# Will this change to a Trainium2 kernel pass its check?

The kernel runs 3 model parts in a row (falcon3, mt5d, qwen306) on the 8 cores of one Trainium2 chip. It is written with Tile and Bass and kept as a source tree under src/, which a build step joins into one file. The check builds it, runs it in the instruction-level simulator with the race detector on, and compares the outputs with a reference. The source before the change passes.

## The change

~~~diff
--- a/src/common/consts.py
+++ b/src/common/consts.py
@@ -52,7 +52,7 @@
         self.rows_in = b.close()
     def load_core(self, k):
         b = k.batch[2]
-        b.load(self.core, self.core[:], self.table[ds(k.pool.partition_id(), 1), :, :].rearrange("c p n -> (c p) n"))
+        b.load(self.core, self.core[:], self.table[ds(k.rank, 1), :, :].rearrange("c p n -> (c p) n"))
         self.core_in = b.close()
     def make(self, k):
         line, g, v = k.G, k.pool, k.dve
--- a/src/common/exchange.py
+++ b/src/common/exchange.py
@@ -13,14 +13,19 @@
         self.block = k.tc.collective(replica_groups=[list(range(8))], sems=sems, shared_outs=shared)
         self.cc = self.block.__enter__()
         self.free = list(self.cc.sems)
-    def send(self, dst, src, block, **pattern):
+    def send(self, dst, src, late, **pattern):
         sem = self.free.pop(0)
-        inc = self.cc.remote_dma_broadcast_einops(dst, src, remote_sem=sem, **pattern)
+        arrival = sem, self.cc.remote_dma_broadcast_einops(dst, src, remote_sem=sem, **pattern), dst
+        if late:
+            return arrival
+        self.arrive(arrival)
+    def arrive(self, arrival, block=False):
+        sem, inc, dst = arrival
         self.cc.wait_inc(sem, inc, acquire=[dst], block_collective=block)
-    def gather(self, dst, src, pattern, block=False):
-        self.send(dst, src, block, repeat=pattern)
-    def scatter(self, dst, src, pattern, block=False):
-        self.send(dst, src, block, rearrange=pattern)
+    def gather(self, dst, src, pattern, late=False):
+        return self.send(dst, src, late, repeat=pattern)
+    def scatter(self, dst, src, pattern):
+        self.send(dst, src, False, rearrange=pattern)
     def to_first(self, dst, slot, src):
         sem = self.free.pop(0)
         for arm in self.tc.SwitchCoreId([mybir.EngineType.Pool], n=ARMS):
--- a/src/falcon3/ffn.py
+++ b/src/falcon3/ffn.py
@@ -13,14 +13,14 @@
         k.P.wait(*rows)
         rows.append(norms.across(k, p.rbc[:, 128 * t:128 * t + 128], p.small[:, 12 + t:13 + t], p.diag2, k.bank[7], t, p.factors_in))
     return rows
-def gate_up(k, m, group, which=(0, 1)):
+def gate_up(k, m, t, group, which=(0, 1)):
     p = k.f
     for i in which:
         w = (p.gate, p.up)[i][group]
-        out = k.bank[m][:, 256 * i:256 * i + 256].rearrange("p (t n) -> p t n", n=128)
+        out = k.bank[m][:, 256 * i + 128 * t:256 * i + 128 * t + 128]
         for j in range(4 * group, 4 * group + 4):
-            x = p.x1_all[:, :, j // 2, 128 * (j % 2):128 * (j % 2) + 128]
-            mm = k.pe.matmul(out, w[:, j % 4, 128 * m:128 * m + 128], x, start=i == 0 and j == 0, stop=j == 15, skip_group_check=True)
+            mm = k.pe.matmul(out, w[:, j % 4, 128 * m:128 * m + 128], p.x1_all[t][:, j // 2, 128 * (j % 2):128 * (j % 2) + 128],
+                             start=i == 0 and j == 0 and t == 0, stop=j == 15, skip_group_check=True)
     return mm
 def unit(k, m, full):
     p = k.f
@@ -36,25 +36,32 @@
     p = k.f
     k.V.wait(act_in)
     return k.V.up(k.dve.tensor_tensor(p.hid[:, m, :], p.act[m % 2][:], p.glu[m % 2][:, 1, :], ALU.mult))
-def run(k, behind):
+def start(k, t):
+    p = k.f
+    k.P.wait(*p.ffn_in[0])
+    for m in range(7):
+        mm = gate_up(k, m, t, 0)
+    k.P.up(mm)
+def finish(k, behind):
     p, acts = k.f, []
     p.hid_in, p.bank_free = [], {}
-    for group in range(2):
-        for i in range(2):
-            k.P.wait(p.ffn_in[group][i])
-            for m in range(7):
-                gate_up(k, m, group, (i,))
-        if group == 0:
-            factor_columns(k)
+    factor_columns(k)
+    for i in range(2):
+        k.P.wait(p.ffn_in[1][i])
+        for m in range(7):
+            for t in range(2):
+                gate_up(k, m, t, 1, (i,))
     p.rows = factor_rows(k)
     behind()
     k.P.wait(*p.rows)
     for group in range(2):
-        gate_up(k, 7, group)
+        for t in range(2):
+            gate_up(k, 7, t, group)
     for group in (2, 3):
         k.P.wait(*p.ffn_in[group])
         for m in range(8):
-            mm = gate_up(k, m, group)
+            gate_up(k, m, 0, group)
+            mm = gate_up(k, m, 1, group)
             if group == 3:
                 acts.append(unit(k, m, k.P.up(mm)))
                 if m:
--- a/src/falcon3/front.py
+++ b/src/falcon3/front.py
@@ -1,6 +1,6 @@
 from src.common import norms
 from src.common.arena import BF16
-from src.common.kernel import ACT, ALU, ds
+from src.common.kernel import ACT, ALU
 from src.common.warm import warm
 from src.falcon3.config import DIM
 def transpose_x(k):
@@ -28,9 +28,10 @@
 def own_x(k):
     p = k.f
     b = k.bank[3].bitcast(BF16)
+    k.P.wait(k.c.core_in)
     for m in range(2):
         for t in range(2):
-            full = k.pe.transpose(b[:, 256 * m + 128 * t:256 * m + 128 * t + 128], p.x_rows[:, t, ds(k.rank * 256 + m, 128, 2)], k.c.ident[:])
+            full = k.pe.transpose(b[:, 256 * m + 128 * t:256 * m + 128 * t + 128], p.x_own[:, t, m::2], k.c.ident[:])
     k.A.wait(k.P.up(full))
     p.own_done = k.A.up(k.act.copy(p.x_ownT[:], b[:, 0:512].rearrange("p (m n) -> p m n", m=2)))
 def token_factors(k):
--- a/src/falcon3/load.py
+++ b/src/falcon3/load.py
@@ -1,7 +1,11 @@
+from src.common.kernel import ds
 def x(k):
     p = k.f
     src = k.ins["falcon3_x"].rearrange("(t p) d -> p t d", p=128)
     p.x_in = [k.w.load(p.x_rows, p.x_rows[:, t, :], src[:, t, :]) for t in range(2)]
+def own_x(k):
+    src = k.ins["falcon3_x"].rearrange("(t p) d -> p t d", p=128)
+    k.batch[2].load(k.f.x_own, k.f.x_own[:], src[:, :, ds(k.rank * 256, 256)])
 def paired(k, tensor, name, lo, hi):
     src = k.ins[name].rearrange("(c p m) n -> p c (m n)", p=128, m=2)
     dst = tensor.rearrange("p (c m) n -> p c (m n)", m=2)
--- a/src/falcon3/plan.py
+++ b/src/falcon3/plan.py
@@ -15,7 +15,7 @@
         self.down = a.region("C").take("f_down", [128, 8, 2048], BF16, (F_FRONT, M_QKV))
         E = a.region("E")
         self.mix_all = [E.take(f"f_mix_all{t}", [128, 8, 256], BF16, (F_ATT, F_WO2)) for t in range(2)]
-        self.x1_all = E.take("f_x1_all", [128, 2, 8, 256], BF16, (F_WO, F_FFN2))
+        self.x1_all = [E.take(f"f_x1_all{t}", [128, 8, 256], BF16, (F_WO, F_FFN2)) for t in range(2)]
         self.x1_own = E.take("f_x1_own", [128, 8, 64], BF16, (F_WO2, M_SELF))
         self.ssq_all = E.take("f_ssq_all", [8, 256], F32, (F_WO, F_FFN))
         E = a.region("E", 0)
@@ -45,6 +45,7 @@
         T = a.region("S", 17, 4)
         self.p = [T.take(f"f_p{t}", [128, 256], BF16, (F_ATT, F_ATT)) for t in range(2)]
         self.pT = [T.take(f"f_pT{t}", [128, 2, 128], BF16, (F_ATT, F_ATT)) for t in range(2)]
+        self.x_own = a.region("S", 19).take("f_x_own", [128, 2, 256], BF16, EARLY)
         self.hid = a.region("S", 0).take("f_hid", [128, 8, 256], BF16, (F_FFN, M_QKV))
         self.act = [a.region("S", 4 + 3 * t).take(f"f_act{t}", [128, 256], F32, (F_FFN, F_FFN2)) for t in range(2)]
         self.glu = [a.region("S", 16 + 2 * t).take(f"f_glu{t}", [128, 2, 256], F32, (F_FFN, F_FFN2)) for t in range(2)]
--- a/src/falcon3/wo.py
+++ b/src/falcon3/wo.py
@@ -36,7 +36,7 @@
             last = k.pool.tensor_copy(dst[:, m, s:s + n // w, at:at + w], src)
     k.G.up(last)
 def send(k, t):
-    k.x.gather(k.f.x1_all[:, t], k.f.x1g[t][:], "R p f -> S p R f")
+    k.x.gather(k.f.x1_all[t][:], k.f.x1g[t][:], "R p f -> S p R f")
 def send_squares(k):
     k.x.gather(k.f.ssq_all[:], k.f.ssq[:], "R p f -> S (R p) f")
 def send_residual(k):
--- a/src/mt5d/load.py
+++ b/src/mt5d/load.py
@@ -13,14 +13,15 @@
     p.w_in["mem"] = [k.w.load(p.mem, p.mem[:, 0, :], ins["mt5d_mem"][0:128, :]),
                      k.w.load(p.mem, p.mem[0:32, 1, :], ins["mt5d_mem"][128:160, :])]
     paired(k, "wck", "w_ck")
+def values(k):
     paired(k, "wcv", "w_cv")
 def first(k, names):
     for n in names:
         paired(k, "w" + n, "w_" + n, 3)
 def second(k):
     plain(k, "wo", "w_o", 3)
+    paired(k, "wcq", "w_cq", 3)
 def third(k):
-    paired(k, "wcq", "w_cq", 3)
     plain(k, "wco", "w_co", 3)
     paired(k, "gate", "w_gate")
     paired(k, "up", "w_up")
--- a/src/mt5d/memory.py
+++ b/src/mt5d/memory.py
@@ -10,7 +10,7 @@
             full = k.pe.transpose(b[:, n * j:n * j + n], p.mem[0:n, t, pairs(j)], c.ident[0:n, 0:n])
         line.wait(k.P.up(full))
         p.memT_in.append(line.up(copy(p.memT[:, :, 128 * t:128 * t + n], b[:, 0:6 * n].rearrange("p (j n) -> p j n", j=6))))
-def project(k):
+def project_keys(k):
     p = k.m
     k.P.wait(*p.memT_in, *p.w_in["wck"])
     b = k.bank[6]
@@ -20,6 +20,8 @@
                              start=m == 0 and j == 0, stop=j == 5, skip_group_check=True)
     k.V.wait(k.P.up(mm))
     k.V.up(k.dve.tensor_copy(p.ck[:], b[:, 0:480].rearrange("p (m n) -> p m n", m=3)))
+def project_values(k):
+    p = k.m
     k.P.wait(*p.w_in["wcv"])
     for t, n, dst, bank in ((0, 128, p.cv, 7), (1, 32, p.cv2, 5)):
         b = k.bank[bank]
@@ -27,9 +29,11 @@
             mm = k.pe.matmul(b[0:n, 0:384], p.memT[:, j, 128 * t:128 * t + n], p.wcv[:, j, :], start=j == 0, stop=j == 5)
         k.A.wait(k.P.up(mm))
         k.A.up(k.act.copy(dst[:], b[0:n, 0:384]))
-def send(k):
+def send_keys(k):
     p = k.m
     k.x.gather(p.ck_all[:], p.ck[:].rearrange("p m n -> p (m n)"), "R p f -> S p R f")
+def send_values(k):
+    p = k.m
     k.x.gather(p.cv_all[:], p.cv[:], "R p f -> S p R f")
     for u in range(2):
         k.x.gather(p.cv_tail[u][:], p.cv2[16 * u:16 * u + 16, :], "R p f -> S (R p) f")
--- a/src/mt5d/plan.py
+++ b/src/mt5d/plan.py
@@ -4,19 +4,18 @@
     def __init__(self, a):
         self.w_in = {}
         D = a.region("D")
-        early = (F_FRONT, F_ATT)
-        self.mem = D.take("m_mem", [128, 2, 768], BF16, early)
-        self.memT = D.take("m_memT", [128, 6, 160], BF16, early)
-        self.wck = D.take("m_wck", [128, 6, 384], BF16, early)
-        self.wcv = D.take("m_wcv", [128, 6, 384], BF16, early)
+        self.mem = D.take("m_mem", [128, 2, 768], BF16, (F_FRONT, F_ATT))
+        self.wck = D.take("m_wck", [128, 6, 384], BF16, (F_FRONT, F_ATT))
+        self.memT = D.take("m_memT", [128, 6, 160], BF16, (F_FRONT, M_QKV))
+        self.wcv = D.take("m_wcv", [128, 6, 384], BF16, (F_FFN, M_QKV))
         X = a.region("X")
-        self.ck = X.take("m_ck", [128, 3, 160], BF16, (F_ATT, F_FFN2))
-        self.cv = X.take("m_cv", [128, 384], BF16, (F_ATT, F_FFN2))
-        self.cv2 = X.take("m_cv2", [32, 384], BF16, (F_ATT, F_FFN2))
-        D = a.region("D")
-        self.ck_all = D.take("m_ck_all", [128, 8, 480], BF16, (F_FFN, M_CROSS))
-        self.cv_all = D.take("m_cv_all", [128, 8, 384], BF16, (F_FFN, M_CROSS))
-        self.cv_tail = [D.take(f"m_cv_tail{u}", [128, 384], BF16, (F_FFN, M_CROSS)) for u in range(2)]
+        self.ck = X.take("m_ck", [128, 3, 160], BF16, (F_ATT, M_SELF))
+        self.cv = X.take("m_cv", [128, 384], BF16, (M_QKV, M_SELF))
+        self.cv2 = X.take("m_cv2", [32, 384], BF16, (M_QKV, M_SELF))
+        self.ck_all = a.region("D").take("m_ck_all", [128, 8, 480], BF16, (M_QKV, M_CROSS))
+        C = a.region("C")
+        self.cv_all = C.take("m_cv_all", [128, 8, 384], BF16, (M_SELF, M_CROSS))
+        self.cv_tail = [C.take(f"m_cv_tail{u}", [128, 384], BF16, (M_SELF, M_CROSS)) for u in range(2)]
         A = a.region("A")
         for n, last in (("wq", M_QKV), ("wk", M_QKV), ("wv", M_QKV), ("wo", M_MID), ("wcq", M_MID)):
             setattr(self, n, A.take("m_" + n, [128, 6, 768], BF16, (F_FFN, last)))
--- a/src/mt5d/qkv.py
+++ b/src/mt5d/qkv.py
@@ -1,5 +1,6 @@
 from src.common.kernel import ACT, ALU
 from src.common.products import columns, plain
+from src.mt5d import memory
 def begin(k, y0):
     p = k.m
     src = k.f.y0T[:, 0:6, :]
@@ -34,8 +35,9 @@
 def send(k):
     p = k.m
     k.x.gather(p.k_all[:], p.k[:].rearrange("p i n -> p (i n)"), "R p f -> S p R f")
-    for u in range(2):
-        k.x.gather(p.v_all[u][:], p.v[12 * u:12 * u + 12, :], "R p f -> S (R p) f")
+    last = [k.x.gather(p.v_all[u][:], p.v[12 * u:12 * u + 12, :], "R p f -> S (R p) f", late=u == 1) for u in range(2)][1]
+    memory.send_keys(k)
+    k.x.arrive(last, block=True)
 def query(k, name, bank, factor=None, sums=None):
     p = k.m
     w = getattr(p, name)
--- a/src/qwen306/plan.py
+++ b/src/qwen306/plan.py
@@ -7,9 +7,8 @@
         self.v_past = B.take("q_v_past", [128, 16, 4, 128], BF16, (F_FFN2 + 1, Q_ATT))
         self.k_rows = B.take("q_k_rows", [128, 16, 4, 128], BF16, (F_FFN2 + 1, Q_QKV))
         self.kT = a.region("C", 16).take("q_kT", [128, 16, 512], BF16, (M_SELF, Q_ATT))
-        C = a.region("C")
-        self.gate = C.take("q_gate", [128, 8, 384], BF16, (M_SELF, Q_FFN))
-        self.up = C.take("q_up", [128, 8, 384], BF16, (M_SELF, Q_FFN))
+        self.gate = a.region("C", 8).take("q_gate", [128, 8, 384], BF16, (M_SELF, Q_FFN))
+        self.up = a.region("D", 7.5).take("q_up", [128, 8, 384], BF16, (M_SELF, Q_FFN))
         self.sum1 = a.region("X").take("q_sum1", [128, 8, 128], BF16, (M_CO, Q_OUT))
         self.sum2 = a.region("B0", 29.5).take("q_sum2", [128, 8, 128], BF16, (M_CO, Q_OUT))
         A = a.region("A")
--- a/src/schedule.py
+++ b/src/schedule.py
@@ -14,16 +14,19 @@
     p = k.f
     with Section(k):
         tables(k, LN_EXP)
-        k.rank = k.pe.partition_id()
         load.x(k)
         k.c.make(k)
         load.gain(k)
         load.turn_rows(k)
         k.c.load(k)
+        k.rank = k.pool.partition_id()
+        load.own_x(k)
         k.c.load_core(k)
         load.qkv(k)
+        k.w.depth = 6
         m_load.memory(k)
         load.wo(k)
+        load.gate_up(k, 0, "gate")
         k.c.make_rest(k)
         front.run(k, attention.start)
         front.own_x(k)
@@ -35,12 +38,13 @@
     attention.send(k, 1)
     with Section(k):
         memory.turn(k)
-        memory.project(k)
+        memory.project_keys(k)
+        warm(k, 4, 6)
     for t in range(2):
         with Section(k):
             if t == 0:
                 k.w.hold_sent(p.mix[1])
-                load.gate_up(k, 0, "gate")
+                load.gate_up(k, 0, "up")
             wo.run(k, t)
         wo.send(k, t)
     with Section(k):
@@ -51,12 +55,17 @@
     wo.send_residual(k)
     with Section(k):
         k.w.hold_sent(p.x1g[1])
-        load.gate_up(k, 0, "up")
-        for group in (1, 2, 3):
+        k.w.depth = 4
+        m_load.values(k)
+        load.gate_up(k, 1)
+        ffn.start(k, 0)
+    with Section(k):
+        ffn.start(k, 1)
+        for group in (2, 3):
             load.gate_up(k, group)
         load.down(k)
-        m_load.first(k, "k")
-        ffn.run(k, lambda: tables(k, SILU))
+        m_load.first(k, "kv")
+        ffn.finish(k, lambda: tables(k, SILU))
         down.first(k)
         down.product(k, (4, 5))
     down.send(k, 0)
@@ -64,7 +73,7 @@
     p = k.m
     with Section(k):
         k.w.hold_sent(k.f.part[0])
-        m_load.first(k, "vq")
+        m_load.first(k, "q")
         m_load.second(k)
         down.product(k, range(6, 13))
     with Section(k):
@@ -77,13 +86,14 @@
     with Section(k):
         qkv.keys_values(k, factor)
     qkv.send(k)
-    memory.send(k)
     with Section(k):
-        k.w.hold_sent(p.k)
+        memory.project_values(k)
+        qkv.query(k, "wq", 4, factor)
+        warm(k, 4, 6)
+    memory.send_values(k)
+    with Section(k):
+        k.w.hold_sent(p.ck)
         m_load.third(k)
-        qkv.query(k, "wq", 4, factor)
-        warm(k, 7, 6)
-    with Section(k):
         q_load.keys(k, 0, 8)
         q_load.front(k)
         m_attention.first(k)
@@ -110,7 +120,6 @@
         reduce.add_up(k, 1, 4, k.A)
         k.turner.run(k, 7, (5, 6, 7))
     with Section(k):
-        q_load.rest(k)
         m_ffn.run(k)
     m_ffn.send(k)
 def qwen306(k):
@@ -125,6 +134,8 @@
         reduce.rows(k, (4, 6))
     reduce.send(k)
     with Section(k):
+        k.w.hold_sent(k.m.part)
+        q_load.rest(k)
         q_qkv.take_x(k, 4)
         warm(k, 7, 4)
         q_qkv.turn(k, *q_qkv.project(k, 5))
@@ -166,7 +177,7 @@
     m.norm = Columns(k, m_config.TILES, m_config.COLS, m_config.DIM, m.sq, m.hg, m.r)
     q.norm = Columns(k, q_config.TILES, q_config.SEQ, q_config.DIM, q.sq, q.hg, q.r)
     k.turner = cache.Turner(k)
-    into = (*f.mix_all, f.x1_all, f.ssq_all, f.x1_own, *f.part_in, m.k_all, *m.v_all, m.ck_all, m.cv_all, *m.cv_tail, m.h_all, m.part_in, m.next_in, q.sum1, q.sum2)
+    into = (*f.mix_all, *f.x1_all, f.ssq_all, f.x1_own, *f.part_in, m.k_all, *m.v_all, m.ck_all, m.cv_all, *m.cv_tail, m.h_all, m.part_in, m.next_in, q.sum1, q.sum2)
     k.x = Exchange(k, 23, [t[:] for t in into] + [t[:, :] for t in (k.y0_all, k.y1_all)])
     with tc.manual_schedule():
         falcon3(k)
~~~

## Review

The diff moves loads, splits memory.project into keys and values, and reorders sends in src/schedule.py. From the top of that file: in which section, relative to which other work, do memory.project and memory.send stand?

~~~text
$ cat -n src/schedule.py | sed -n '1,80p'
1	from src.common.consts import Consts
2	from src.common.exchange import Exchange
3	from src.common.kernel import Kernel
4	from src.common.lines import Section
5	from src.common.norms import Columns
6	from src.common.warm import warm
7	from src.falcon3 import attention, down, ffn, front, load, plan, reduce, wo
8	from src.mt5d import attention as m_attention, config as m_config, cross, ffn as m_ffn, load as m_load, memory, out, plan as m_plan, qkv, reduce as m_reduce
9	from src.qwen306 import attention as q_attention, cache, config as q_config, ffn as q_ffn, load as q_load, plan as q_plan, qkv as q_qkv
10	LN_EXP, SILU, GELU = "natural_log_exp_and_others", "silu_and_others", "gelu_apprx_tanh_and_others"
11	def tables(k, name):
12	    k.act.preload_act_table_set(name)
13	def falcon3(k):
14	    p = k.f
15	    with Section(k):
16	        tables(k, LN_EXP)
17	        k.rank = k.pe.partition_id()
18	        load.x(k)
19	        k.c.make(k)
20	        load.gain(k)
21	        load.turn_rows(k)
22	        k.c.load(k)
23	        k.c.load_core(k)
24	        load.qkv(k)
25	        m_load.memory(k)
26	        load.wo(k)
27	        k.c.make_rest(k)
28	        front.run(k, attention.start)
29	        front.own_x(k)
30	        warm(k, 7, 2)
31	        attention.first(k)
32	    attention.send(k, 0)
33	    with Section(k):
34	        attention.second(k)
35	    attention.send(k, 1)
36	    with Section(k):
37	        memory.turn(k)
38	        memory.project(k)
39	    for t in range(2):
40	        with Section(k):
41	            if t == 0:
42	                k.w.hold_sent(p.mix[1])
43	                load.gate_up(k, 0, "gate")
44	            wo.run(k, t)
45	        wo.send(k, t)
46	    with Section(k):
47	        wo.squares(k)
48	        wo.residual(k)
49	        warm(k, 4, 20)
50	    wo.send_squares(k)
51	    wo.send_residual(k)
52	    with Section(k):
53	        k.w.hold_sent(p.x1g[1])
54	        load.gate_up(k, 0, "up")
55	        for group in (1, 2, 3):
56	            load.gate_up(k, group)
57	        load.down(k)
58	        m_load.first(k, "k")
59	        ffn.run(k, lambda: tables(k, SILU))
60	        down.first(k)
61	        down.product(k, (4, 5))
62	    down.send(k, 0)
63	def mt5d(k):
64	    p = k.m
65	    with Section(k):
66	        k.w.hold_sent(k.f.part[0])
67	        m_load.first(k, "vq")
68	        m_load.second(k)
69	        down.product(k, range(6, 13))
70	    with Section(k):
71	        tables(k, LN_EXP)
72	        qkv.begin(k, reduce.add_up(k, 0, 4, k.V))
73	        qkv.mask(k)
74	        down.product(k, (13,))
75	        factor = p.norm.factors(k.bank[5], p.small[0:32, 15:16])
76	        down.product(k, (14, 15))
77	    with Section(k):
78	        qkv.keys_values(k, factor)
79	    qkv.send(k)
80	    memory.send(k)
~~~

src/schedule.py lines 37-38 and 77-80 give the old places of memory.project and memory.send; the new warm(k, 4, 6) beside query in bank 4 is one hazard. Others: wcv loading late, ck and cv lifetimes, the late v_all arrival. What does src/mt5d/qkv.py do with bank 4 in query?

~~~text
$ cat -n src/mt5d/qkv.py | sed -n '1,60p'
1	from src.common.kernel import ACT, ALU
2	from src.common.products import columns, plain
3	def begin(k, y0):
4	    p = k.m
5	    src = k.f.y0T[:, 0:6, :]
6	    p.norm.begin(src, "mt5d_g_a", y0, p.h)
7	    k.G.wait(y0)
8	    p.x_in = k.G.up(k.pool.tensor_copy(p.x[:], src))
9	def mask(k):
10	    c = k.c
11	    k.dve.tensor_scalar(k.m.mask[:], c.key_at[:], c.core[:, 0:1], -1.0e30, ALU.is_gt, ALU.mult)
12	def factored(k, out, bank, full, factor):
13	    n = out.shape[2]
14	    k.V.wait(full, factor)
15	    b = k.bank[bank][:, 0:192].rearrange("p (i n) -> p i n", i=6)[:, :, 0:n]
16	    return k.V.up(k.dve.tensor_tensor(out, b, k.m.r[:, 0:n].unsqueeze(1).to_broadcast([128, 6, n]), ALU.mult))
17	def keys_values(k, factor):
18	    p = k.m
19	    k.P.wait(p.norm.ready, *p.w_in["wk"])
20	    keys = factored(k, p.k[:], 6, columns(k, k.bank[6], p.wk, p.h, 6, 6, 32, plain), factor)
21	    col = p.small[0:32, 15:16]
22	    for bank, lo, hi in ((7, 0, 512), (5, 512, 768)):
23	        b = k.bank[bank]
24	        k.P.wait(*p.w_in["wv"])
25	        for j in range(6):
26	            mm = k.pe.matmul(b[0:32, 0:hi - lo], p.h[:, j, :], p.wv[:, j, lo:hi], start=j == 0, stop=j == 5)
27	        full = k.P.up(mm)
28	        if bank == 7:
29	            k.V.wait(full, factor)
30	            k.V.up(k.dve.tensor_scalar(p.v[:, lo:hi], b[0:32, 0:hi - lo], col, None, ALU.mult))
31	        else:
32	            k.A.wait(full, factor)
33	            k.A.up(k.act.activation(p.v[:, lo:hi], b[0:32, 0:hi - lo], ACT.Copy, scale=col))
34	def send(k):
35	    p = k.m
36	    k.x.gather(p.k_all[:], p.k[:].rearrange("p i n -> p (i n)"), "R p f -> S p R f")
37	    for u in range(2):
38	        k.x.gather(p.v_all[u][:], p.v[12 * u:12 * u + 12, :], "R p f -> S (R p) f")
39	def query(k, name, bank, factor=None, sums=None):
40	    p = k.m
41	    w = getattr(p, name)
42	    if sums is not None:
43	        factor = p.norm.factors(k.bank[sums])
44	    k.P.wait(p.norm.ready, *p.w_in[name])
45	    p.q_in = factored(k, p.q[:], bank, columns(k, k.bank[bank], w, p.h, 6, 6, 32, plain), factor)
~~~

src/mt5d/qkv.py lines 12-16 and 39-45 have V read columns 0 to 191 of bank 4 after a line wait, and p.q_in is that V count. The diff's warm(k, 4, 6) follows query in the same section. Which columns does warm write, and where else in src is warm or hold_sent used?

~~~text
$ grep -rnE 'def warm|warm\(|k\.pe\.matmul\(|hold_sent|\.depth|def factored|q_in|k\.rank|partition_id|batch\[' src
src/schedule.py:17:        k.rank = k.pe.partition_id()
src/schedule.py:30:        warm(k, 7, 2)
src/schedule.py:42:                k.w.hold_sent(p.mix[1])
src/schedule.py:49:        warm(k, 4, 20)
src/schedule.py:53:        k.w.hold_sent(p.x1g[1])
src/schedule.py:66:        k.w.hold_sent(k.f.part[0])
src/schedule.py:82:        k.w.hold_sent(p.k)
src/schedule.py:85:        warm(k, 7, 6)
src/schedule.py:94:        warm(k, 2, 3)
src/schedule.py:96:        k.G.wait(p.q_in)
src/schedule.py:108:        k.w.hold_sent(p.hn)
src/schedule.py:123:        warm(k, 5, 2)
src/schedule.py:129:        warm(k, 7, 4)
src/schedule.py:131:        warm(k, 7, 5)
src/schedule.py:134:        warm(k, 5, 7)
src/schedule.py:138:    k.is_first = k.sp.partition_id() == 0
src/schedule.py:142:        warm(k, 7, 4)
src/schedule.py:147:        warm(k, 7, 3)
src/schedule.py:154:        warm(k, 7, 8)
src/qwen306/attention.py:9:    new = k.P.up(k.pe.matmul(n[:, 0:16], p.qrow[:].rearrange("p j n -> p (j n)"), p.k[:], start=True, stop=True))
src/qwen306/attention.py:12:            mm = k.pe.matmul(b[32 * j:32 * j + 32, :], p.qpad[:, 4 * j + i, :], p.kT[:, 4 * j + i, :], start=i == 0, stop=i == 3)
src/qwen306/attention.py:41:    k.pe.matmul(o[:, 0:32], p.v[:], p.pT[0:16, 4, :], start=True, stop=False, skip_group_check=True)
src/qwen306/attention.py:45:            mm = k.pe.matmul(o[:, 2 * i:2 * i + 2], p.v_past[:, i, t, :], p.pT[:, t, 2 * i:2 * i + 2], start=False, stop=t == 3, skip_group_check=True)
src/qwen306/qkv.py:28:        mm = k.pe.matmul(v[0:16, 0:128], p.h[:, j, :], p.wv[:, j, :], start=j == 0, stop=j == 7)
src/qwen306/qkv.py:40:    total = k.P.up(k.pe.matmul(n[:, 0:48], c.ones_f[:], p.usq[:], start=True, stop=True))
src/qwen306/qkv.py:42:    half = k.P.up(k.pe.matmul(r[:, 0:48], c.turn[:], p.u[:], start=True, stop=True))
src/common/products.py:7:            mm = k.pe.matmul(bank[:, at + tokens * i:at + tokens * i + tokens], w[:, j, how(i)], src[:, j, :],
src/common/products.py:12:        mm = k.pe.matmul(bank[:, 0:width], k.c.ident[:], parts(s), start=s == 0, stop=s == 7 and last is None)
src/common/products.py:14:        mm = k.pe.matmul(bank[:, 0:width], k.c.ident[:], last, start=False, stop=True)
src/common/warm.py:1:def warm(k, bank, count):
src/common/warm.py:4:        mm = k.pe.matmul(k.bank[bank][:], k.c.zero[:, 0:128], k.c.zero[:], start=True, stop=True)
src/common/stream.py:7:        self.depth, self.marks, self.held = 4, [], []
src/common/stream.py:11:        if len(self.marks) >= self.depth:
src/common/stream.py:12:            self.line.wait(self.marks[-self.depth])
src/common/stream.py:21:    def hold_sent(self, tensor):
src/common/consts.py:44:        b, ins = k.batch[1], k.ins
src/common/consts.py:54:        b = k.batch[2]
src/common/consts.py:55:        b.load(self.core, self.core[:], self.table[ds(k.pool.partition_id(), 1), :, :].rearrange("c p n -> (c p) n"))
src/common/norms.py:12:    mm = k.P.up(k.pe.matmul(bank[:, 0:128], c.ones_f[:], diag[:, t, :], start=True, stop=True))
src/common/norms.py:33:            mm = k.pe.matmul(bank[:, 0:n], k.c.ones[:], self.sq[:, i, :], start=i == 0, stop=i == self.tiles - 1)
(77 lines in all)
~~~

The grep put warm's matmul at src/common/warm.py line 4, writing the whole of k.bank[bank]; src/common/stream.py lines 7-21 hold depth and hold_sent. Line 2, 3 and 5 of warm.py were not shown. Does warm make P wait for the last reader of the bank before it writes, which decides the bank 4 hazard?

~~~text
$ cat -n src/common/warm.py | sed -n '1,20p'
1	def warm(k, bank, count):
2	    k.P.wait(k.c.zero_in)
3	    for _ in range(count):
4	        mm = k.pe.matmul(k.bank[bank][:], k.c.zero[:, 0:128], k.c.zero[:], start=True, stop=True)
5	    return k.P.up(mm)
~~~

src/common/warm.py lines 1-5 make P wait on k.c.zero_in and then write all of the bank, with no wait on V. So the bank 4 hazard turns on the section: src/schedule.py line 4 imports Section from src.common.lines. Do Section, wait and up add ordering among engines within a section, or only at its ends?

~~~text
$ cat -n src/common/lines.py | sed -n '1,60p'
1	class Counter:
2	    def __init__(self, k, name):
3	        self.k, self.sem, self.n, self.base, self.clocks = k, k.tc.alloc_semaphore(name), 0, 0, {}
4	        k.counters.append(self)
5	    def up(self, ins, by=1, line=None):
6	        ins.then_inc(self.sem, by)
7	        self.n += by
8	        self.clocks[self.n] = dict(line.seen)
9	        return self, self.n
10	def implies(mark, other):
11	    (who, n), (c, m) = mark, other
12	    return n >= m if who is c else who.clocks[n].get(c, 0) >= m
13	class Line(Counter):
14	    def __init__(self, k, eng, name):
15	        super().__init__(k, name)
16	        self.eng, self.seen, self.name, self.open = eng, {}, name, set()
17	    def up(self, ins):
18	        mark = super().up(ins, 1, self)
19	        for touched in self.open:
20	            self.k.section.touch(mark, *touched)
21	        self.open = set()
22	        return mark
23	    def wait(self, *marks):
24	        for m in marks:
25	            if m is None:
26	                continue
27	            who, n = m
28	            if n > who.base and n > self.seen.get(who, 0):
29	                self.eng.wait_ge(who.sem, n - who.base)
30	                for c, v in (*who.clocks[n].items(), (who, n)):
31	                    self.seen[c] = max(v, self.seen.get(c, 0))
32	class Engine:
33	    def __init__(self, line):
34	        self.line = line
35	    def __getattr__(self, name):
36	        method, line = getattr(self.line.eng, name), self.line
37	        def call(*args, **kw):
38	            named = (("out" if i == 0 else "", a) for i, a in enumerate(args))
39	            for key, a in (*named, *kw.items()):
40	                if hasattr(a, "tensor"):
41	                    line.open.add((a.tensor.name, key in ("out", "accum_out")))
42	            return method(*args, **kw)
43	        return call
44	class Section:
45	    def __init__(self, k):
46	        self.k, self.done, self.last = k, {}, {}
47	    def __enter__(self):
48	        for c in self.k.counters:
49	            c.base = c.n
50	        self.body = self.k.tc.tile_critical(done=self.done)
51	        self.body.__enter__()
52	        self.k.section = self
53	        return self
54	    def touch(self, mark, name, writes):
55	        who, n = mark
56	        self.last.setdefault((name, writes), {})[who] = n
57	    def marks(self, name):
58	        found = dict(self.last.get((name, True), {}))
59	        if not (found and name in self.k.arena.constants):
60	            for who, n in self.last.get((name, False), {}).items():
~~~

src/common/lines.py lines 28-42 issue only the waits named in wait, and touch merely records accesses for the section, lines 54-56; no other ordering shows inside it. Open still: rank register, region offsets and the removed names. Which lines in src use k.rank, region, x1_all or the memory calls, and what defines region and EARLY?

~~~text
$ grep -rnE 'k\.rank|def region|EARLY|region\("(S|C|D|X)"|x1_all|memory\.|q_load\.rest|self\.batch =|def take|def columns|capacity|SIZE' src
src/schedule.py:17:        k.rank = k.pe.partition_id()
src/schedule.py:37:        memory.turn(k)
src/schedule.py:38:        memory.project(k)
src/schedule.py:80:    memory.send(k)
src/schedule.py:113:        q_load.rest(k)
src/schedule.py:169:    into = (*f.mix_all, f.x1_all, f.ssq_all, f.x1_own, *f.part_in, m.k_all, *m.v_all, m.ck_all, m.cv_all, *m.cv_tail, m.h_all, m.part_in, m.next_in, q.sum1, q.sum2)
src/qwen306/plan.py:9:        self.kT = a.region("C", 16).take("q_kT", [128, 16, 512], BF16, (M_SELF, Q_ATT))
src/qwen306/plan.py:10:        C = a.region("C")
src/qwen306/plan.py:13:        self.sum1 = a.region("X").take("q_sum1", [128, 8, 128], BF16, (M_CO, Q_OUT))
src/qwen306/plan.py:46:        S = a.region("S", 8, 5)
src/qwen306/qkv.py:4:def take_x(k, bank):
src/common/products.py:4:def columns(k, bank, w, src, tiles, depth, tokens, how=pairs, at=0):
src/common/arena.py:5:SIZE = {F32: 4, BF16: 2}
src/common/arena.py:7:    size = SIZE[dtype]
src/common/arena.py:29:    def region(self, name, at=0.0, size=None):
src/common/arena.py:38:    def take(self, name, shape, dtype, live):
src/common/kernel.py:22:        self.batch = [Batch(self, f"c{i}", line) for i, line in enumerate((self.A, self.A, self.G))]
src/mt5d/cross.py:16:            mm = k.pe.matmul(out, p.q[half, h // 2, :], memory.keys(k, h, 128 * u, 128 * u + n), start=True, stop=True)
src/mt5d/cross.py:55:        for n, (values, keys, t) in enumerate(memory.values(k, h)):
src/mt5d/plan.py:6:        D = a.region("D")
src/mt5d/plan.py:12:        X = a.region("X")
src/mt5d/plan.py:16:        D = a.region("D")
src/mt5d/plan.py:33:        S = a.region("S", 4, 4)
src/mt5d/plan.py:44:        S = a.region("S", 13, 8)
src/mt5d/plan.py:49:        S = a.region("S", 13, 8)
src/falcon3/front.py:33:            full = k.pe.transpose(b[:, 256 * m + 128 * t:256 * m + 128 * t + 128], p.x_rows[:, t, ds(k.rank * 256 + m, 128, 2)], k.c.ident[:])
src/falcon3/plan.py:3:EARLY = (F_FRONT, F_FRONT)
src/falcon3/plan.py:9:        self.x_rows = A.take("f_x_rows", [128, 2, 2048], BF16, EARLY)
src/falcon3/plan.py:10:        self.xT = A.take("f_xT", [128, 16, 256], BF16, EARLY)
src/falcon3/plan.py:11:        self.wq, self.wk, self.wv = (A.take(f"f_w{n}", [128, 16, 256], BF16, EARLY) for n in "qkv")
src/falcon3/plan.py:15:        self.down = a.region("C").take("f_down", [128, 8, 2048], BF16, (F_FRONT, M_QKV))
src/falcon3/plan.py:18:        self.x1_all = E.take("f_x1_all", [128, 2, 8, 256], BF16, (F_WO, F_FFN2))
src/falcon3/plan.py:25:        self.junk = a.region("E", 8).take("f_junk", [128, 2048], BF16, EARLY)
src/falcon3/plan.py:26:        S = a.region("S", 0, 8)
src/falcon3/plan.py:32:        F = a.region("S", 8, 9)
src/falcon3/plan.py:33:        self.t1, self.t2 = (F.take(f"f_t{i}", [128, 2, 256], F32, EARLY) for i in (1, 2))
src/falcon3/plan.py:34:        self.cos, self.sin = (F.take(f"f_{n}", [128, 256], F32, EARLY) for n in ("cos", "sin"))
src/falcon3/plan.py:35:        self.cos_rows, self.sin_rows = (F.take(f"f_{n}_rows", [128, 2, 128], BF16, EARLY) for n in ("cos", "sin"))
src/falcon3/plan.py:36:        self.diag = F.take("f_diag", [128, 2, 128], F32, EARLY)
src/falcon3/plan.py:37:        self.gain, self.gain_raw = F.take("f_gain", [128, 16], F32, EARLY), F.take("f_gain_raw", [128, 16], BF16, EARLY)
(48 lines in all)
~~~

The grep shows k.rank read only at front.py line 33, which the diff removes, k.batch[2] on line G at kernel.py line 22, and falcon3/plan.py line 3 setting EARLY to F_FRONT alone. Region and take stand at src/common/arena.py lines 29-38. Do they refuse overlapping tiles, and what offsets and region sizes decide the moved ones?

~~~text
$ cat -n src/common/arena.py | sed -n '1,80p'
1	from concourse import mybir
2	KIB = 1024
3	REGIONS = {"K": 7, "A": 48, "B0": 32, "B1": 32, "C": 32, "D": 15, "E": 18, "S": 21, "X": 2.5}
4	F32, BF16 = mybir.dt.float32, mybir.dt.bfloat16
5	SIZE = {F32: 4, BF16: 2}
6	def row_bytes(shape, dtype):
7	    size = SIZE[dtype]
8	    for n in shape[1:]:
9	        size *= n
10	    return size
11	class Arena:
12	    def __init__(self, nc):
13	        self.nc, self.total = nc, int(sum(REGIONS.values()) * KIB)
14	        self.base = -(-nc._sbuf_addr_for_side(None) // 32) * 32
15	        self.slab = nc.alloc_sbuf_tensor("slab", [128, self.total], mybir.dt.uint8)
16	        self.taken, self.constants = [], set()
17	        self.bank = [nc.alloc_psum_tensor(f"bank{i}", [128, 512], F32) for i in range(8)]
18	        self.tensors = {b.name: b for b in self.bank}
19	    def place(self, name, shape, dtype, at, live):
20	        end = at + row_bytes(shape, dtype)
21	        assert at % 32 == 0 and end <= self.total, (name, at, end)
22	        for other, lo, hi, span in self.taken:
23	            apart = at >= hi or end <= lo or live[0] > span[1] or span[0] > live[1]
24	            assert apart, f"{name} {at}..{end} {live} meets {other} {lo}..{hi} {span}"
25	        self.taken.append((name, at, end, live))
26	        t = self.nc.alloc_sbuf_tensor_at(name, list(shape), dtype, offset=self.base + at)
27	        self.tensors[t.name] = t
28	        return t
29	    def region(self, name, at=0.0, size=None):
30	        names = list(REGIONS)
31	        start = int(sum(REGIONS[n] for n in names[:names.index(name)]) * KIB)
32	        end = start + int(REGIONS[name] * KIB)
33	        at = start + int(at * KIB)
34	        return Region(self, at, end if size is None else at + int(size * KIB))
35	class Region:
36	    def __init__(self, arena, at, end):
37	        self.arena, self.at, self.end = arena, at, end
38	    def take(self, name, shape, dtype, live):
39	        t = self.arena.place(name, shape, dtype, self.at, live)
40	        self.at += -(-row_bytes(shape, dtype) // 32) * 32
41	        assert self.at <= self.end, f"{name}: region over by {self.at - self.end}"
42	        return t
~~~

arena.py lines 20-25 assert byte or lifetime separation, and memT starts at 7680 within D (3072 for mem plus 4608 for wck), where q_up starts; phases M_QKV and M_SELF part them. Depth and hold_sent remain: src/common/stream.py lines 7-21. What does each wait on?

~~~text
$ cat -n src/common/stream.py | sed -n '1,45p'
1	from src.common.lines import Counter
2	DEPTH = 6
3	class Stream:
4	    def __init__(self, k):
5	        self.k, self.line = k, k.S
6	        self.slots = [Counter(k, f"w{i}") for i in range(DEPTH)]
7	        self.depth, self.marks, self.held = 4, [], []
8	    def load(self, tensor, dst, src):
9	        slot = self.slots[len(self.marks) % DEPTH]
10	        self.line.wait((slot, slot.n))
11	        if len(self.marks) >= self.depth:
12	            self.line.wait(self.marks[-self.depth])
13	        mark = slot.up(self.line.eng.dma_start(out=dst, in_=src), 16, self.line)
14	        self.marks.append(mark)
15	        for touched in ((tensor.name, True), *self.held):
16	            self.k.section.touch(mark, *touched)
17	        self.held = []
18	        return mark
19	    def hold(self, *marks):
20	        self.line.wait(*marks)
21	    def hold_sent(self, tensor):
22	        sp = self.line.eng
23	        sp.clobber_nop([sp.lower_ap(tensor[:])])
24	        self.held.append((tensor.name, True))
25	    def hold_for(self, *tensors):
26	        sp = self.line.eng
27	        sp.keepalive_nop([sp.lower_ap(t[:]) for t in tensors])
28	        self.held += [(t.name, False) for t in tensors]
29	class Batch:
30	    def __init__(self, k, name, line):
31	        self.k, self.count, self.tensors, self.line = k, Counter(k, name), set(), line
32	    def load(self, tensor, dst, src):
33	        self.count.up(self.line.eng.dma_start(out=dst, in_=src), 16, self.line)
34	        self.tensors.add(tensor.name)
35	    def close(self):
36	        mark = (self.count, self.count.n)
37	        for name in self.tensors:
38	            self.k.section.touch(mark, name, True)
39	        return mark
~~~

The arena lines leave the bank 4 question as before: warm has no wait on V. In mt5d/qkv.py line 45 the matmul comes from columns at src/common/products.py line 4. Does columns end with a P count alone, or does it hold P until the bank has been read?

~~~text
$ cat -n src/common/products.py | sed -n '1,20p'
1	from src.common.tokens import pairs
2	def plain(i):
3	    return slice(128 * i, 128 * i + 128)
4	def columns(k, bank, w, src, tiles, depth, tokens, how=pairs, at=0):
5	    for i in range(tiles):
6	        for j in range(depth):
7	            mm = k.pe.matmul(bank[:, at + tokens * i:at + tokens * i + tokens], w[:, j, how(i)], src[:, j, :],
8	                             start=at == 0 and i == 0 and j == 0, stop=j == depth - 1, skip_group_check=True)
9	    return k.P.up(mm)
10	def added(k, bank, parts, width, last=None):
11	    for s in range(8):
12	        mm = k.pe.matmul(bank[:, 0:width], k.c.ident[:], parts(s), start=s == 0, stop=s == 7 and last is None)
13	    if last is not None:
14	        mm = k.pe.matmul(bank[:, 0:width], k.c.ident[:], last, start=False, stop=True)
15	    return k.P.up(mm)
~~~

stream.py lines 8-13 wait on the slot's last load and on marks[-depth], and line 23 puts a clobber_nop before a later load; products.py line 9 returns a bare P count. Before the bank 4 pair runs, can a section's exit in src/common/lines.py lines 57 onward make the build refuse?

~~~text
$ cat -n src/common/lines.py | sed -n '57,100p'
57	    def marks(self, name):
58	        found = dict(self.last.get((name, True), {}))
59	        if not (found and name in self.k.arena.constants):
60	            for who, n in self.last.get((name, False), {}).items():
61	                found[who] = max(n, found.get(who, 0))
62	        found = list(found.items())
63	        return [m for m in found if not any(implies(o, m) for o in found if o is not m)]
64	    def __exit__(self, *exc):
65	        if exc[0] is None:
66	            for c in self.k.counters:
67	                if c.n > c.base:
68	                    self.done[c.sem, c.n - c.base] = []
69	                assert not getattr(c, "open", None), f"{c.name}: no mark behind the uses of {c.open}"
70	            for name in dict.fromkeys(name for name, _ in self.last):
71	                for who, n in self.marks(name):
72	                    self.done.setdefault((who.sem, n - who.base), []).append(self.k.arena.tensors[name][:])
73	        self.k.section = None
74	        return self.body.__exit__(*exc)
~~~

The late arrival of v_all and the block flag in the diff depend on src/common/exchange.py, whose send hunk is shown there. What do its remaining lines say about the order of a send, its wait_inc and the count of semaphores?

~~~text
$ cat -n src/common/exchange.py | sed -n '1,50p'
1	from concourse import mybir
2	from concourse.libnrt import ArmIdentity, get_dma_mask_from_physical
3	ARMS = 128
4	def core_of(arm, rank):
5	    first = int(arm) - int(arm) % 8
6	    chip = [ArmIdentity(first + q, n=ARMS) for q in range(8)]
7	    return next(a.pa for a in chip if a.logical % 8 == rank)
8	def route(arm, source, target):
9	    return get_dma_mask_from_physical(core_of(arm, source).phys, core_of(arm, target).phys)
10	class Exchange:
11	    def __init__(self, k, sems, shared):
12	        self.tc = k.tc
13	        self.block = k.tc.collective(replica_groups=[list(range(8))], sems=sems, shared_outs=shared)
14	        self.cc = self.block.__enter__()
15	        self.free = list(self.cc.sems)
16	    def send(self, dst, src, block, **pattern):
17	        sem = self.free.pop(0)
18	        inc = self.cc.remote_dma_broadcast_einops(dst, src, remote_sem=sem, **pattern)
19	        self.cc.wait_inc(sem, inc, acquire=[dst], block_collective=block)
20	    def gather(self, dst, src, pattern, block=False):
21	        self.send(dst, src, block, repeat=pattern)
22	    def scatter(self, dst, src, pattern, block=False):
23	        self.send(dst, src, block, rearrange=pattern)
24	    def to_first(self, dst, slot, src):
25	        sem = self.free.pop(0)
26	        for arm in self.tc.SwitchCoreId([mybir.EngineType.Pool], n=ARMS):
27	            rank, target = arm.logical % 8, core_of(arm, 0)
28	            self.cc.remote_dma(slot(rank), src, remote_sem=sem, pid=target.pnc, routing_id=target.rid,
29	                               dma_engine_mask=route(arm, rank, 0))
30	            if rank == 0:
31	                self.cc.wait_inc(sem, sum(route(arm, r, 0).bit_count() for r in range(8)), acquire=[dst])
32	    def close(self):
33	        self.block.__exit__(None, None, None)
~~~

exchange.py lines 16-19 issue the broadcast, then wait_inc with one free semaphore each; lines.py lines 64-74 mark tiles at section exit and line 69 asserts only on unmarked uses. Build ordering of the held arrival stays unseen. In src/common/kernel.py, are k.V and k.P separate engines, and what is k.bank?

~~~text
$ cat -n src/common/kernel.py | sed -n '1,50p'
1	import concourse.bass as bass
2	from concourse import mybir
3	from src.common.arena import BF16, Arena
4	from src.common.lines import Engine, Line
5	from src.common.stream import Batch, Stream
6	ACT = mybir.ActivationFunctionType
7	ALU = mybir.AluOpType
8	X = mybir.AxisListType.X
9	ds = bass.ds
10	class Kernel:
11	    def __init__(self, tc, ins, outs):
12	        self.tc, self.nc, self.ins, self.outs = tc, tc.nc, ins, outs
13	        self.counters, self.section = [], None
14	        nc = tc.nc
15	        self.P, self.A, self.V, self.G, self.S = (Line(self, e, n) for e, n in (
16	            (nc.tensor, "pe"), (nc.scalar, "act"), (nc.vector, "dve"), (nc.gpsimd, "pool"), (nc.sync, "sp")))
17	        self.pe, self.act, self.dve, self.pool = (Engine(line) for line in (self.P, self.A, self.V, self.G))
18	        self.sp = nc.sync
19	        self.arena = Arena(nc)
20	        self.bank = self.arena.bank
21	        self.w = Stream(self)
22	        self.batch = [Batch(self, f"c{i}", line) for i, line in enumerate((self.A, self.A, self.G))]
23	        self.y0_all = nc.dram_tensor("y0_all", [256, 2048], BF16)
24	        self.y1_all = nc.dram_tensor("y1_all", [192, 768], BF16)
~~~

kernel.py lines 15-20 show that P is nc.tensor, V is nc.vector, and bank comes from arena.py line 17 as PSUM tensors. The lines shown order nothing between warm in bank 4 and V's read of that bank. Held arrival, build ordering of the moved tiles and the S offset of x_own were not fully closed. Does the check report this unordered pair?

## Verdict

1. The diff moves query(k, "wq", 4, factor) into the section with project_values and changes the warm after it from bank 7 to bank 4. 2. query (mt5d/qkv.py 39-45) calls columns, which fills bank 4 columns 0-191 and returns a P count (products.py 4-9). factored (lines 12-16) makes V wait for it, then V reads those columns into p.q. 3. warm (warm.py 1-5) makes P wait on zero_in alone, then writes the whole of bank 4. Before, it wrote bank 7, so V's read was safe. 4. Now nothing makes P wait for V: lines.py 28-42 issue only named waits, and Section adds none inside. P and V are separate engines (kernel.py 15-16). This likely fires: a write of bank 4 beside V's read. 5. The other new warm in bank 4 follows project_keys, which uses bank 6; the diff shows project_keys waiting on memT_in first. 6. Memory: arena.py 20-25 assert separation. memT and q_up share D from 7680 but M_QKV and M_SELF part them; cv_all and tails end at 7680 of C, below q_gate at 8192. x_own at S 19 KiB was not checked against every tile. 7. Stream depth 6 matches six slots (stream.py 2-13). Rank moves to pool, and batch[2] is on G. 8. Still open: whether the build can order the late arrival and the sends of values; exchange.py 16-19 does not decide it. It weighs less than the unordered bank 4 pair, so a data race is likely.

Forecast: data race.

## The check

~~~text
tile_stack_falcon3_mt5d_qwen306.py: 41 modules, 1717 lines
E   concourse.bass_interp.WorkerRaceCondition: Worker process crashed during simulation: 1 (exit code 1), 2 (exit code 1), 3 (exit code 1), 4 (exit code 1), 5 (exit code 1), 6 (exit code 1), 7 (exit code 1), 8 (exit code 1)
E   Worker 1 raised bass_rust.PsumBankConflict: PSUM bank conflict (core 0): DVE READ(bank4) and the earlier PE WRITE(bank4) both use PSUM bank 4, partitions 0-31, and nothing orders them: the earlier instruction is PE instruction #1050 and engine DVE is only synchronized with PE instructions through #1049. Two engines may not access one 2048-byte PSUM bank within the same 32-partition quadrant at the same time, reads included and whether or not their bytes overlap (here partitions 0-127 on PE and 0-127 on DVE): the bank is one single-ported RAM per partition and the hardware does not arbitrate. On trn2 the NEFF runs to completion and NRT reports TRAINIUM_NC_ERROR_TYPE_PSUM_COLLISION (NRT_EXEC_COMPLETED_WITH_ERR, code 1004), a colliding read can return corrupted data and a colliding Activation or DVE write is mostly dropped; measured for every pairing of a PE write, an Activation read or write and a DVE read or write in one block, clean across quadrants and across banks. Order the two with a semaphore wait, or put them on different banks. (neuron-cc's scheduler fences such pairs, in 
E   Prior Instruction I-1951 :  PE Matmult out=[dt.float32@bank4_set:[[512, 128], [1, 512]]] in=[dt.bfloat16@timed_kernel/c_zero_102_set:[[512, 128], [1, 512]], dt.bfloat16@timed_kernel/c_zero_102_set:[[512, 128], [1, 128]]] start_tensor_calc=True stop_tensor_calc=True tile_size=(128, 128) tile_position=(0, 0)  layer=timed_kernel
E   Current Instruction I-1950 : DVE TensorTensor wait:S[dve]>=64 out=[dt.bfloat16@timed_kernel/m_q_203_set:[[192, 128], [1, 192]]] in=[dt.float32@bank4_set:[[512, 128], [1, 192]], dt.float32@timed_kernel/m_r_202_set:[[32, 128], [0, 6], [1, 32]]] op=AluOpType.mult  update:S[dve]++1 layer=timed_kernel
E   Prior WRITE AP: PhysicalAccessPattern(ap=[[512, 128], [1, 512]], offset=0, dtype=dt.float32, dynamic_ap_info=None, memref='bank4', memsetref='bank4_set', shape_register=None, bass_ap=None)
E   Current READ AP: PhysicalAccessPattern(ap=[[512, 128], [1, 192]], offset=0, dtype=dt.float32, dynamic_ap_info=None, memref='bank4', memsetref='bank4_set', shape_register=None, bass_ap=None)
E   Prior Instruction Traceback:
E     File "test_sim_stack_falcon3_mt5d_qwen306.py", line 1161, in test_tile_stack_falcon3_mt5d_qwen306
E       _rtest()
E     File "test_sim_stack_falcon3_mt5d_qwen306.py", line 867, in test_tile_stack_falcon3_mt5d_qwen306
E       _ret = tile_stack_falcon3_mt5d_qwen306_kernel(tc, ins, outs)
E     File "src/main.py:6, in tile_stack_falcon3_mt5d_qwen306_kernel
E       schedule__run(tc, ins, outs)
E     File "src/schedule.py:184, in schedule__run
E       schedule__mt5d(k)
E     File "src/schedule.py:92, in schedule__mt5d
E       common_warm__warm(k, 4, 6)
E     File "src/common/warm.py:4, in common_warm__warm
E       mm = k.pe.matmul(k.bank[bank][:], k.c.zero[:, 0:128], k.c.zero[:], start=True, stop=True)
E     File "src/common/lines.py:42, in call
E       return method(*args, **kw)
E   Current Instruction Traceback:
E     File "test_sim_stack_falcon3_mt5d_qwen306.py", line 1161, in test_tile_stack_falcon3_mt5d_qwen306
E       _rtest()
E     File "test_sim_stack_falcon3_mt5d_qwen306.py", line 867, in test_tile_stack_falcon3_mt5d_qwen306
E       _ret = tile_stack_falcon3_mt5d_qwen306_kernel(tc, ins, outs)
E     File "src/main.py:6, in tile_stack_falcon3_mt5d_qwen306_kernel
E       schedule__run(tc, ins, outs)
E     File "src/schedule.py:184, in schedule__run
E       schedule__mt5d(k)
E     File "src/schedule.py:91, in schedule__mt5d
E       mt5d_qkv__query(k, "wq", 4, factor)
E     File "src/mt5d/qkv.py:47, in mt5d_qkv__query
E       p.q_in = mt5d_qkv__factored(k, p.q[:], bank, common_products__columns(k, k.bank[bank], w, p.h, 6, 6, 32, common_products__plain), factor)
E     File "src/mt5d/qkv.py:17, in mt5d_qkv__factored
E       return k.V.up(k.dve.tensor_tensor(out, b, k.m.r[:, 0:n].unsqueeze(1).to_broadcast([128, 6, n]), common_kernel__ALU.mult))
E     File "src/common/lines.py:42, in call
E       return method(*args, **kw)
E   (The other workers' errors are in this exception's `raised`, and on stderr.)
1 failed
~~~

## Finding the cause

The output names PE writing bank4 in warm at schedule.py line 92 and DVE reading it in factored, called by query on line 91, unordered. The message names a semaphore wait or different banks as remedies; another bank is looked for here. Which banks do lines 80-110 of the changed src/schedule.py name, before and after that warm?

~~~text
$ cat -n src/schedule.py | sed -n '76,125p'
76	        m_load.first(k, "q")
77	        m_load.second(k)
78	        down.product(k, range(6, 13))
79	    with Section(k):
80	        tables(k, LN_EXP)
81	        qkv.begin(k, reduce.add_up(k, 0, 4, k.V))
82	        qkv.mask(k)
83	        down.product(k, (13,))
84	        factor = p.norm.factors(k.bank[5], p.small[0:32, 15:16])
85	        down.product(k, (14, 15))
86	    with Section(k):
87	        qkv.keys_values(k, factor)
88	    qkv.send(k)
89	    with Section(k):
90	        memory.project_values(k)
91	        qkv.query(k, "wq", 4, factor)
92	        warm(k, 4, 6)
93	    memory.send_values(k)
94	    with Section(k):
95	        k.w.hold_sent(p.ck)
96	        m_load.third(k)
97	        q_load.keys(k, 0, 8)
98	        q_load.front(k)
99	        m_attention.first(k)
100	    with Section(k):
101	        m_attention.second(k)
102	        out.add_to_x(k, "wo", 7)
103	        p.norm.begin(p.x[:], "mt5d_g_c", p.x_in, p.h)
104	        warm(k, 2, 3)
105	        qkv.query(k, "wcq", 1, sums=0)
106	        k.G.wait(p.q_in)
107	    down.send(k, 1)
108	    with Section(k):
109	        cross.first(k)
110	    with Section(k):
111	        cross.second(k)
112	        out.add_to_x(k, "wco", 4)
113	        p.norm.begin(p.x[:], "mt5d_g_m", p.x_in)
114	        p.norm.scaled(k.bank[2], p.hn[:], (3, 3))
115	    k.x.gather(p.h_all[:], p.hn[:].rearrange("p i n -> p (i n)"), "R p f -> S p R f")
116	    with Section(k):
117	        tables(k, GELU)
118	        k.w.hold_sent(p.hn)
119	        q_load.values(k, 0, 8)
120	        reduce.add_up(k, 1, 4, k.A)
121	        k.turner.run(k, 7, (5, 6, 7))
122	    with Section(k):
123	        m_ffn.run(k)
124	    m_ffn.send(k)
125	def qwen306(k):
~~~

The section also holds memory.project_values, which the diff places in src/mt5d/memory.py with banks 7 and 5 listed in its loop header. What exactly does the changed file put on those two banks, and which engine reads each?

~~~text
$ cat -n src/mt5d/memory.py | sed -n '1,45p'
1	from src.common.arena import BF16
2	from src.common.tokens import pairs
3	def turn(k):
4	    p, c = k.m, k.c
5	    p.memT_in = []
6	    k.P.wait(*p.w_in["mem"])
7	    for t, n, bank, line, copy in ((0, 128, 7, k.V, k.dve.tensor_copy), (1, 32, 6, k.A, k.act.copy)):
8	        b = k.bank[bank].bitcast(BF16)
9	        for j in range(6):
10	            full = k.pe.transpose(b[:, n * j:n * j + n], p.mem[0:n, t, pairs(j)], c.ident[0:n, 0:n])
11	        line.wait(k.P.up(full))
12	        p.memT_in.append(line.up(copy(p.memT[:, :, 128 * t:128 * t + n], b[:, 0:6 * n].rearrange("p (j n) -> p j n", j=6))))
13	def project_keys(k):
14	    p = k.m
15	    k.P.wait(*p.memT_in, *p.w_in["wck"])
16	    b = k.bank[6]
17	    for m in range(3):
18	        for j in range(6):
19	            mm = k.pe.matmul(b[:, 160 * m:160 * m + 160], p.wck[:, j, 128 * m:128 * m + 128], p.memT[:, j, :],
20	                             start=m == 0 and j == 0, stop=j == 5, skip_group_check=True)
21	    k.V.wait(k.P.up(mm))
22	    k.V.up(k.dve.tensor_copy(p.ck[:], b[:, 0:480].rearrange("p (m n) -> p m n", m=3)))
23	def project_values(k):
24	    p = k.m
25	    k.P.wait(*p.w_in["wcv"])
26	    for t, n, dst, bank in ((0, 128, p.cv, 7), (1, 32, p.cv2, 5)):
27	        b = k.bank[bank]
28	        for j in range(6):
29	            mm = k.pe.matmul(b[0:n, 0:384], p.memT[:, j, 128 * t:128 * t + n], p.wcv[:, j, :], start=j == 0, stop=j == 5)
30	        k.A.wait(k.P.up(mm))
31	        k.A.up(k.act.copy(dst[:], b[0:n, 0:384]))
32	def send_keys(k):
33	    p = k.m
34	    k.x.gather(p.ck_all[:], p.ck[:].rearrange("p m n -> p (m n)"), "R p f -> S p R f")
35	def send_values(k):
36	    p = k.m
37	    k.x.gather(p.cv_all[:], p.cv[:], "R p f -> S p R f")
38	    for u in range(2):
39	        k.x.gather(p.cv_tail[u][:], p.cv2[16 * u:16 * u + 16, :], "R p f -> S (R p) f")
40	def keys(k, h, lo, hi):
41	    m, i = h // 2, h % 2
42	    a, j = m // 3, m % 3
43	    return k.m.ck_all[64 * i:64 * i + 64, 4 * a:4 * a + 4, 160 * j + lo:160 * j + hi]
44	def values(k, h):
45	    a, j = h // 6, h % 6
~~~

schedule.py lines 86-99 put keys_values before that section and m_attention.first after it; memory.py lines 26-31 show banks 7 and 5 read by A, so warm there would collide as well. qkv.py line 20 has V finish with bank 6 a section earlier. What does m_attention.first do with bank 6 at the start?

~~~text
$ cat -n src/mt5d/attention.py | sed -n '1,60p'
1	from src.common import softmax
2	from src.common.arena import BF16
3	from src.common.kernel import X
4	from src.common.warm import warm
5	from src.mt5d import out
6	from src.mt5d.config import SCALE
7	def scores(k, g):
8	    p = k.m
9	    b = k.bank[g]
10	    k.P.wait(p.q_in)
11	    for i in range(4):
12	        h = 4 * g + i
13	        half = slice(64 * (h % 2), 64 * (h % 2) + 64)
14	        keys = p.k_all[half, :, 24 * (h // 2):24 * (h // 2) + 24]
15	        k.pe.matmul(b[32 * i:32 * i + 32, 0:192].rearrange("p (r n) -> p r n", r=8), p.q[half, h // 2, :], keys, start=True, stop=True)
16	    return k.P.up(k.pe.matmul(b[:, 0:192], k.c.ident[:], p.mask[:], start=False, stop=True, skip_group_check=True))
17	def exps(k, g, full):
18	    p = k.m
19	    rows = k.bank[g][:, 0:192]
20	    m, r = p.small[:, 2 * g:2 * g + 1], p.small[:, 2 * g + 1:2 * g + 2]
21	    k.V.wait(full)
22	    ready = softmax.shift(k, m, SCALE, k.V.up(k.dve.reduce_max(m, rows, X)))
23	    out = p.p[g][:].rearrange("p (u r n) -> p r u n", u=2, r=8)
24	    return softmax.exps(k, out, rows.rearrange("p (r u n) -> p r u n", r=8, u=2), m, SCALE, r, ready)
25	def turned(k, g, rows):
26	    p = k.m
27	    b = k.bank[3 + g].bitcast(BF16)
28	    k.P.wait(rows)
29	    for u in range(2):
30	        full = k.pe.transpose(b[0:96, 128 * u:128 * u + 128], p.p[g][:, 96 * u:96 * u + 96], k.c.ident[:])
31	    line, copy = (k.V, k.dve.tensor_copy) if g == 1 else (k.A, k.act.copy)
32	    line.wait(k.P.up(full))
33	    return line.up(copy(p.pT[g][:], b[0:96, 0:256].rearrange("p (u n) -> p u n", u=2)))
34	def first(k):
35	    p = k.m
36	    full = [scores(k, g) for g in range(3)]
37	    done = [exps(k, g, full[g]) for g in range(3)]
38	    p.rows = [softmax.divide(k, p.p[g][:], p.small[:, 2 * g + 1:2 * g + 2], done[g]) for g in range(3)]
39	    warm(k, 7, 7)
40	def second(k):
41	    p = k.m
42	    rows = p.rows
43	    turns = [turned(k, g, rows[g]) for g in range(3)]
44	    def product(h, out):
45	        g, i = h // 4, h % 4
46	        k.P.wait(turns[g])
47	        for u in range(2):
48	            mm = k.pe.matmul(out, p.v_all[u][:, 64 * h:64 * h + 64], p.pT[g][:, u, 32 * i:32 * i + 32], start=u == 0, stop=u == 1, skip_group_check=True)
49	        return mm
50	    out.mix(k, (6, 0), product)
~~~

A warm in bank 6 must not overwrite a value there that is still to be read. The file src/mt5d/attention.py, which the diff does not touch, is one neighbour. Which other lines in src name bank 6 or a bank by variable, so that a value kept in bank 6 across the query section would show?

~~~text
$ grep -rnE 'k\.bank\[' src
src/schedule.py:84:        factor = p.norm.factors(k.bank[5], p.small[0:32, 15:16])
src/schedule.py:114:        p.norm.scaled(k.bank[2], p.hn[:], (3, 3))
src/schedule.py:159:        factor = p.norm.factors(k.bank[6])
src/qwen306/attention.py:7:    b, n = k.bank[6], k.bank[7]
src/qwen306/attention.py:19:    b = k.bank[6]
src/qwen306/attention.py:30:    b = k.bank[0].bitcast(BF16)
src/qwen306/attention.py:40:    o = k.bank[1]
src/qwen306/ffn.py:5:    b = k.bank[bank]
src/qwen306/ffn.py:13:    b = k.bank[bank]
src/qwen306/ffn.py:18:    b = k.bank[bank]
src/qwen306/ffn.py:32:        b = k.bank[banks[h]].bitcast(BF16)
src/qwen306/cache.py:10:            ps = k.bank[bank].bitcast(BF16)
src/qwen306/qkv.py:6:    b = k.bank[bank]
src/qwen306/qkv.py:16:    b, v = k.bank[2], k.bank[3]
src/qwen306/qkv.py:17:    mark = p.norm.sums(k.bank[sums], column=True)
src/qwen306/qkv.py:20:    p.s_in = k.V.up(k.dve.tensor_scalar(p.r[:], k.bank[sums][:, 0:16], scale / DIM, scale * EPS, ALU.mult, ALU.add))
src/qwen306/qkv.py:22:    k.A.wait(k.A.up(k.act.activation(p.col[:], k.bank[sums][0:16, 64:65], ACT.Ln, bias=c.eps[0:16, :], scale=1.0 / DIM)))
src/qwen306/qkv.py:33:    b, n, r = k.bank[2], k.bank[4], k.bank[5]
src/qwen306/qkv.py:51:    k.A.up(k.act.activation(p.v[:], k.bank[3][0:16, 0:128], ACT.Copy, scale=p.col[:]))
src/common/warm.py:4:        mm = k.pe.matmul(k.bank[bank][:], k.c.zero[:, 0:128], k.c.zero[:], start=True, stop=True)
src/mt5d/reduce.py:6:    b = k.bank[banks[0]]
src/mt5d/reduce.py:9:    b = k.bank[banks[1]].bitcast(BF16)
src/mt5d/cross.py:9:    b = (k.bank[2 * g], k.bank[2 * g + 1])
src/mt5d/cross.py:20:    b = (k.bank[2 * g], k.bank[2 * g + 1])
src/mt5d/cross.py:30:    b = k.bank[6 + g % 2].bitcast(BF16)
src/mt5d/memory.py:8:        b = k.bank[bank].bitcast(BF16)
src/mt5d/memory.py:16:    b = k.bank[6]
src/mt5d/memory.py:27:        b = k.bank[bank]
src/mt5d/attention.py:9:    b = k.bank[g]
src/mt5d/attention.py:19:    rows = k.bank[g][:, 0:192]
src/mt5d/attention.py:27:    b = k.bank[3 + g].bitcast(BF16)
src/mt5d/ffn.py:5:    b = (k.bank[2 * m], k.bank[2 * m + 1])
src/mt5d/ffn.py:20:        b = k.bank[4 + u]
src/mt5d/qkv.py:16:    b = k.bank[bank][:, 0:192].rearrange("p (i n) -> p i n", i=6)[:, :, 0:n]
src/mt5d/qkv.py:21:    keys = factored(k, p.k[:], 6, columns(k, k.bank[6], p.wk, p.h, 6, 6, 32, plain), factor)
src/mt5d/qkv.py:24:        b = k.bank[bank]
src/mt5d/qkv.py:45:        factor = p.norm.factors(k.bank[sums])
src/mt5d/qkv.py:47:    p.q_in = factored(k, p.q[:], bank, columns(k, k.bank[bank], w, p.h, 6, 6, 32, plain), factor)
src/mt5d/out.py:7:        b = k.bank[bank]
src/mt5d/out.py:16:    w, b = getattr(p, name), k.bank[bank]
(63 lines in all)
~~~

Lines of src/mt5d/attention.py show first using banks 0 to 2 and warm in bank 7, and bank 6 first met in second's out.mix argument; the bank grep, cut at 40 of 63, shows no bank 6 value kept across query. Does the check pass once warm is on bank 6 instead?

The message names a PSUM bank conflict: DVE reads bank4 in factored (src/mt5d/qkv.py line 17, called from query on line 47 and src/schedule.py line 91), PE writes bank4 in warm (src/common/warm.py line 4, from src/schedule.py line 92). columns fills bank 4 and returns a P count; DVE waits for that count and then reads. PE goes on at once: warm waits on zero_in alone, so its matmul, PE instruction 1050, comes after the last one DVE is synchronized with, 1049. Before the change warm wrote bank 7 there. The change brought project_values into the section, which uses banks 7 and 5 with A as reader, and moved warm to bank 4, where query's result is still being read. Bank 6 was last read by V in keys_values, one section earlier.

~~~diff
--- a/src/schedule.py
+++ b/src/schedule.py
@@ -89,7 +89,7 @@
     with Section(k):
         memory.project_values(k)
         qkv.query(k, "wq", 4, factor)
-        warm(k, 4, 6)
+        warm(k, 6, 6)
     memory.send_values(k)
     with Section(k):
         k.w.hold_sent(p.ck)
~~~

The bank 4 conflict should go away, since PE then writes bank 6, which no line of that section reads by name. The section exit marks bank 6 for later users. The kernel likely passes, unless a second fault hidden behind this one, such as the order of the late arrivals, shows itself.

~~~text
tile_stack_falcon3_mt5d_qwen306.py: 41 modules, 1717 lines
Relative error of output 0 in the simulator: 4.502e-03
Relative error of output 1 in the simulator: 7.207e-03
Relative error of output 2 in the simulator: 7.350e-03
1 passed
~~~

## Why

In the section of src/schedule.py that begins with project_values, the change calls query on bank 4 and then warm on the same bank. In src/mt5d/qkv.py, factored makes V wait for the P count that columns returns, and V then reads columns 0 to 191 of bank 4 into p.q. In src/common/warm.py the only wait names zero_in, and P then writes the whole bank; nothing there makes P wait for V's read. The check reported a PsumBankConflict, DVE READ(bank4) against PE WRITE(bank4), traced to these two calls. Changing that warm's bank from 4 to 6, and nothing else, gave a pass.

To carry away: after query on bank 4, warm with no wait on V's read failed on bank 4, and held on bank 7 before the change and on bank 6 in the version that passed.

Read before the verdict: src/schedule.py:1-80, src/mt5d/qkv.py:1-60, src/common/warm.py:1-20, src/common/lines.py:1-60, src/common/arena.py:1-80, src/common/stream.py:1-45, src/common/products.py:1-20, src/common/lines.py:57-100, src/common/exchange.py:1-50, src/common/kernel.py:1-50.
